# Will this change to a Trainium2 kernel pass its check?

The kernel runs 3 model parts in a row (internlm, longf, tinymoe) on the 8 cores of one Trainium2 chip. It is written with Tile and Bass and kept as a source tree under src/, which a build step joins into one file. The check builds it, runs it in the instruction-level simulator with the race detector on, and compares the outputs with a reference. The source before the change passes.

## The change

~~~diff
--- a/src/common/exchange.py
+++ b/src/common/exchange.py
@@ -7,7 +7,11 @@
         sem = self.handle.sems[self.used]
         self.used += 1
         got = self.handle.remote_dma_broadcast_einops(out, src, remote_sem=sem, **pattern)
-        self.handle.wait_inc(sem, got, acquire=[out])
+        if self.used <= 2:
+            for n in range(8):
+                self.handle.wait_inc(sem, got // 8, block_collective=True, acquire=[out] if n == 7 else [])
+        else:
+            self.handle.wait_inc(sem, got, acquire=[out])
     def gather(self, out, src, pattern, **sizes):
         self._send(out, src, repeat=pattern, sizes=sizes)
     def scatter(self, out, src, pattern, **sizes):
~~~

## Review

The diff splits the wait for the first two exchanges of a handle into eight waits of got // 8 each with block_collective=True. How are used, sems and the handle set in the changed file, and which calls go through _send?

~~~text
$ cat -n src/common/exchange.py | sed -n '1,40p'
1	from contextlib import contextmanager
2	from src.common.types import CHIP
3	class Exchange:
4	    def __init__(self, handle):
5	        self.handle, self.used = handle, 0
6	    def _send(self, out, src, **pattern):
7	        sem = self.handle.sems[self.used]
8	        self.used += 1
9	        got = self.handle.remote_dma_broadcast_einops(out, src, remote_sem=sem, **pattern)
10	        self.handle.wait_inc(sem, got, acquire=[out])
11	    def gather(self, out, src, pattern, **sizes):
12	        self._send(out, src, repeat=pattern, sizes=sizes)
13	    def scatter(self, out, src, pattern, **sizes):
14	        self._send(out, src, rearrange=pattern, sizes=sizes)
15	@contextmanager
16	def exchange(tc, outs, sends, stream=None):
17	    with tc.collective(replica_groups=CHIP, shared_outs=outs, sems=sends, stream=stream) as handle:
18	        yield Exchange(handle)
~~~

Lines 3 to 10 show that used starts at 0 for each Exchange and that every send takes its own semaphore from handle.sems; lines 16 to 18 show the handle comes from tc.collective. Which callers open an exchange, and with which sends and stream?

~~~text
$ grep -rnE 'exchange\(|Exchange|\.gather\(|\.scatter\(|block_collective|tc\.collective|wait_inc' src
src/tinymoe/output.py:13:    link.scatter(plan.parts[:], plan.part[:], "R t (S c) -> S t R c")
src/tinymoe/output.py:17:    link.gather(plan.y_all[:], plan.total[:], "R t c -> S t R c")
src/schedule.py:37:        self.link = self.links.enter_context(exchange(self.k.tc, outs, sends, stream))
src/schedule.py:140:            lambda: (output3.partial(k, p, self.sums, rows), output3.scatter(self.link, p)),
src/schedule.py:141:            lambda: output3.gather(k, self.link, p),
src/internlm/output.py:10:    link.gather(plan.y_all[i][:], y[:], "R t c -> S t R c")
src/internlm/attention.py:34:    link.gather(plan.mix_all[i][:], mix[:], "R e g t -> S e R g t")
src/common/exchange.py:3:class Exchange:
src/common/exchange.py:10:        self.handle.wait_inc(sem, got, acquire=[out])
src/common/exchange.py:16:def exchange(tc, outs, sends, stream=None):
src/common/exchange.py:17:    with tc.collective(replica_groups=CHIP, shared_outs=outs, sems=sends, stream=stream) as handle:
src/common/exchange.py:18:        yield Exchange(handle)
src/longf/near.py:58:    link.scatter(plan.near_parts[:], plan.near_part[:], "R t (S c) -> S t R c")
src/longf/near.py:61:    link.gather(plan.near_sum[:], plan.near_total[:], "R t c -> S t R c")
src/longf/own.py:24:    link.gather(plan.midT_all[:], plan.midT[:], "R p s t -> S p R s t")
src/longf/own.py:38:    link.scatter(plan.parts[:], plan.part[:].rearrange("p r s t -> p r (s t)"), "R p S c -> S p R c")
src/longf/own.py:46:    link.gather(plan.y_rows[:, :], plan.y[:], "R (h t) c -> S (R t) (h c)", h=2)
src/longf/attention.py:55:    link.gather(plan.near_mix_all[:], plan.near_mix[:], "R e t -> S e R t")
src/longf/attention.py:57:    link.scatter(plan.mix_all[:], plan.mix[:], "R e (S t) -> S e R t")
~~~

The grep shows one opener, src/schedule.py:37, and eleven gather or scatter calls on a link in attention, output, near and own files. From line 37: how are outs, sends and stream chosen, and how long does a link last?

~~~text
$ cat -n src/schedule.py | sed -n '1,80p'
1	import re
2	from contextlib import ExitStack
3	from src import score
4	from src.common.exchange import exchange
5	from src.common.pe import keep_warm
6	from src.common.program import Program
7	from src.common.types import F32, P
8	from src.internlm import attention as attention1
9	from src.internlm import loads as loads1
10	from src.internlm import output as output1
11	from src.internlm import qkv as qkv1
12	from src.internlm import tokens as tokens1
13	from src.internlm.config import STEPS as STEPS1
14	from src.internlm.config import TILES as TILES1
15	from src.internlm.plan import Plan as Plan1
16	from src.longf import attention as attention2
17	from src.longf import loads as loads2
18	from src.longf import near, own
19	from src.longf import qkv as qkv2
20	from src.longf import tokens as tokens2
21	from src.longf.plan import Plan as Plan2
22	from src.tinymoe import experts as experts3
23	from src.tinymoe import loads as loads3
24	from src.tinymoe import output as output3
25	from src.tinymoe import tokens as tokens3
26	from src.tinymoe.plan import Plan as Plan3
27	QUARTER = STEPS1 // 4
28	class Schedule:
29	    def __init__(self, k):
30	        self.k, self.core, self.pool_core = k, k.nc.sync.partition_id(), k.nc.gpsimd.partition_id()
31	        self.one, self.two, self.three = Plan1(k), Plan2(k), Plan3(k)
32	        self.links = ExitStack()
33	        self.link = self.mark = None
34	        self.steps = self.internlm() | self.longf() | self.tinymoe()
35	    def connect(self, outs, sends, stream=None):
36	        self.links.close()
37	        self.link = self.links.enter_context(exchange(self.k.tc, outs, sends, stream))
38	    def play(self, words):
39	        for word in words.split():
40	            name, numbers, mark = re.fullmatch(r"([A-Za-z])(\d*)(?:@(\d+))?", word).groups()
41	            self.mark = mark and int(mark)
42	            self.steps[name](*map(int, numbers))
43	    def load(self, loads):
44	        self.k.stream.load(loads, self.mark)
45	    def begin(self):
46	        self.load(loads1.first_loads(self.k, self.one))
47	        self.connect([t[:] for t in self.one.mix_all[:-1] + self.one.y_all[:-1]], 2 * (TILES1 - 1))
48	    def internlm(self):
49	        k, p = self.k, self.one
50	        return {
51	            "I": lambda: self.load(loads1.output_loads(k, p)),
52	            "R": lambda i: tokens1.statistics(k, p, i, self.pool_core),
53	            "F": lambda i: tokens1.flip_tokens(k, p, i),
54	            "G": lambda c: tokens1.fold_gain(k, p, c),
55	            "J": lambda i, q: qkv1.project(k, p, i, range(q * QUARTER, (q + 1) * QUARTER)),
56	            "K": lambda i: qkv1.flip_heads(k, p, i),
57	            "S": lambda i: attention1.weigh(k, p, i),
58	            "T": lambda i: attention1.flip_weights(k, p, i),
59	            "V": lambda i: attention1.mix_values(k, self.link, p, i),
60	            "O": lambda i: output1.project_out(k, self.link, p, i),
61	            "U": lambda i: output1.store_output(k, p, i),
62	        }
63	    def longf(self):
64	        k, p = self.k, self.two
65	        def flip_tokens(j):
66	            tokens2.keep_rows(k, p, self.one, j)
67	            tokens2.flip_tokens(k, p, self.one, j)
68	        def near_links():
69	            last = (self.one.mix_all[-1], self.one.y_all[-1])
70	            self.connect([t[:] for t in (p.near_mix_all, p.near_parts, p.near_sum, *last)], 5, "near")
71	        def last_links():
72	            arrivals = (p.mix_all, p.midT_all, p.parts, self.three.parts, self.three.y_all)
73	            self.connect([t[:] for t in arrivals] + [p.y_rows[:, :]], 6, "last")
74	        group = attention2.near_group()
75	        tile = attention2.tile_group
76	        near_steps = (
77	            lambda: near.begin_projection(k, p, self.one),
78	            lambda: near.end_projection(k, p),
79	            lambda: near.flip_mid(k, p),
80	            lambda: near.lift(k, p),
~~~

The diff's new argument is block_collective, absent from src/ before. Where does lib/ define it and what does it do to wait_inc?

~~~text
$ grep -rnE 'block_collective|def wait_inc' lib/concourse
(library or docs, not printed)
~~~

Line 47 of src/schedule.py opens 2 * (TILES1 - 1) sends, lines 70 and 73 open 5 and 6, so the changed branch takes the first two of each. The library grep pointed to lib/concourse/tile.py, wait_inc at 727 and its argument through 806. Does a blocking wait execute on Pool, and what threshold and ordering do eight waits on one semaphore get?

~~~text
$ cat -n lib/concourse/tile.py | sed -n '727,806p'
(library or docs, not printed)
~~~

Lines 746 to 774 of lib/concourse/tile.py answer yes: a blocking wait executes on Pool and holds that collective's later sends; lines 727 to 806 do not show how partial counts are judged. Which docs lines say whether an executed wait may be met by several senders' increments?

~~~text
$ grep -rnE '(partial|intermediate|ambiguous|different|any|which|prefix|subset).{0,60}(increments|arrivals)|(increments|arrivals).{0,60}(ambiguous|any order|partial|whichever|different|indistinguish)|[Ss]emaphore race' docs
(library or docs, not printed)
~~~

The docs grep decided nothing: its one hit, docs/trainium-docs/trace-analysis.md:557, concerns profiler timing. Still open is the count below the total that several peers can reach, from the got // 8 in the diff. Where in lib/ is the rule on remote_wait_inc counts, and what does remote_dma_broadcast_einops return?

~~~text
$ grep -rnE 'def (remote_wait_inc|remote_dma_broadcast_einops|remote_dma_broadcast)\b|[Ss]emaphore race|(subset|ambiguous|partial|prefix|some) (of )?(the |its |their )?(increments|arrivals|peers|sends)|(met|reached|satisfied) by (other|different|any|another)' lib/concourse
(library or docs, not printed)
~~~

The last search pointed to lib/concourse/bass.py, remote_dma_broadcast_einops at 811 and remote_wait_inc at 848, with declarations at lib/concourse/bass_core_rust.pyi:284 and 350; it did not show the rule on counts. What count does the send return, and how do several waits on one slot accumulate or get checked?

~~~text
$ cat -n lib/concourse/bass_core_rust.pyi | sed -n '325,404p'
(library or docs, not printed)
~~~

The stub shows only signatures: data_deps_only is an optional argument, and neither the returned count nor the rule on partial waits is there. The search also gave lib/concourse/bass.py:811 and 848. What does bass.py say of the send's return value and of remote_wait_inc increments that sum on one slot?

~~~text
$ cat -n lib/concourse/bass.py | sed -n '811,890p'
(library or docs, not printed)
~~~

Lines 811 to 853 of lib/concourse/bass.py forward to Rust and answer neither point. The earlier library grep pointed to lib/concourse/tile.py:952, the handle's own send. What does that method return, 8 times what per-sender count?

~~~text
$ cat -n lib/concourse/tile.py | sed -n '952,1030p'
(library or docs, not printed)
~~~

Lines 988 to 1009 of lib/concourse/tile.py show the count is trigger.ins.remote_sem_inc(), returned whole; its value and how many senders it sums stay unshown. The first src/ grep showed src/internlm/attention.py:34 sending into plan.mix_all. Is that send guarded by a branch per core, and what do the lines around it do?

~~~text
$ cat -n src/internlm/attention.py | sed -n '1,50p'
1	from src.common.evac import copy
2	from src.common.pe import chain, flip
3	from src.common.softmax import softmax
4	from src.common.types import BF16, F32, P
5	from src.internlm.config import HEAD, QUERIES, SCALE
6	BANK_TILES = 4
7	def score(k, plan, i, g):
8	    ring = k.pairs if i < BANK_TILES else k.wide
9	    out = ring.take("score", [P, i + 1, P], F32)
10	    query, keys = plan.qkT[:, i, g, :], plan.qkT[:, :, QUERIES, :]
11	    for first in range(0, i + 1, BANK_TILES):
12	        last = min(first + BANK_TILES, i + 1)
13	        k.nc.tensor.matmul(out[:, first:last, :], lhsT=query, rhs=keys[:, first:last, :], start=True, stop=last <= i)
14	    chain(k.nc, out[:, i, :], [(k.consts.ident[:], k.consts.upto[:])], start=False)
15	    return out
16	def weigh(k, plan, i):
17	    scores = [score(k, plan, i, g)[:].rearrange("t j r -> t (j r)") for g in range(QUERIES)]
18	    tiles = plan.weighted[i] = [plan.weights.take() for _ in range(QUERIES)]
19	    flat = [t[:].rearrange("t j r -> t (j r)")[:, : (i + 1) * P] for t in tiles]
20	    softmax(k.nc, flat, scores, SCALE, plan.small.take()[:])
21	def flip_weights(k, plan, i):
22	    count = i + 1
23	    turned = plan.weightsT.take()
24	    for g, engine in enumerate(("dve", "act")):
25	        bank = k.turns.take("turn", [P, count, P], BF16)
26	        flip(k.nc, bank, [plan.weighted[i][g][:, j, :] for j in range(count)], k.consts.ident)
27	        copy(k.nc, engine, turned[:, :count, g, :], bank[:])
28	    plan.weighted[i] = turned
29	def mix_values(k, link, plan, i):
30	    out = k.mixes.take("mix", [HEAD, QUERIES, P], F32)
31	    chain(k.nc, out[:], [(plan.v[:, j, :], plan.weighted[i][:, j]) for j in range(i + 1)])
32	    mix = plan.mix.take()
33	    copy(k.nc, "act", mix[:], out[:])
34	    link.gather(plan.mix_all[i][:], mix[:], "R e g t -> S e R g t")
~~~

Lines 29 to 34 of src/internlm/attention.py show no branch per core; the wait follows this core's own gather. The open hazard is a count below the total that any peer's arrival may meet. Where does lib/ word the rule or error about unordered increments of a semaphore that is waited on?

~~~text
$ grep -rnE '([Rr]ac(e|es|y)\b.{0,80}([Ss]em|wait|increment))|(([Ss]emaphore|[Ww]ait|increment).{0,80}\b[Rr]ac(e|es|y)\b)|(part|fewer|less|below).{0,40}(arrivals|total|of the peers|whole count)|unordered.{0,40}(increment|wait|sem)' lib/concourse
(library or docs, not printed)
~~~

The last search showed that a SemaphoreRace error exists (lib/concourse/race_detector.py:11) but did not show its rule, and the value of remote_sem_inc() was not printed. The count hazard thus stays open and weighs most. Does the check report that the seven waits below the total can be met by different peers' increments?

## Verdict

1. The change replaces one wait for got with eight waits for got // 8 that execute on Pool, for the first two sends of each link (src/common/exchange.py:5-10; links at src/schedule.py:47, 70, 73).
2. Before, the marker executed nothing and the readers of out waited for the whole count (lib/concourse/tile.py:739-746).
3. Deadlock: a blocking wait holds this collective's later sends (tile.py:746-749). In _send the core's own transfer precedes its waits, and src/internlm/attention.py:29-34 has no branch per core. For that gather the set's own send is thus out before the wait; the other callers were not opened, so this is closed for that gather alone and likely for them.
4. Data: the eighth wait acquires out. If got is a multiple of 8, the sum is the whole count. Its value was not seen (tile.py:1009), so early reading stays open, weighed low.
5. Count: the send touches eight cores (tile.py:988), and the arrivals land on one semaphore. The first seven executed waits stand below the total. Peers' increments are likely unordered among themselves, so a wait for one eighth can be met by whichever peer arrives first. Before, the total needed every arrival. SemaphoreRace exists (lib/concourse/race_detector.py:11); its rule was not read, so this is open.
6. The count weighs most: the detector likely rejects the first partial wait, a semaphore race.

Forecast: semaphore race.

## The check

~~~text
tile_stack_internlm_longf_tinymoe.py: 36 modules, 1160 lines
E   concourse.bass_interp.WorkerRaceCondition: Worker process crashed during simulation: 4 (exit code 1), 7 (exit code 1), 8 (exit code 1)
E   Worker 4 raised bass_rust.SemaphoreRace: Pool (I-657) waits for semaphore $133 collective_0_88 >= 2, which can be met by core 3 (I-652) (incremented it to 2) and also by core 6 (I-652) (incremented it to 4): on hardware the wait may pass after either.
E   (The other workers' errors are in this exception's `raised`, and on stderr.)
1 failed
~~~

## Finding the cause

The check reported SemaphoreRace: worker 4's Pool waits for $133 collective_0_88 >= 2, which core 3's or core 6's increment can meet. The source of the count and the line of the failing wait were not in that message. What does check.log add on the other workers' counts, senders and source lines?

~~~text
$ grep -rnE 'SemaphoreRace|exchange\.py|waits for semaphore' check.log
30:bass_rust.SemaphoreRace: Pool (I-657) waits for semaphore $133 collective_0_88 >= 2, which can be met by core 3 (I-652) (incremented it to 2) and also by core 6 (I-652) (incremented it to 4): on hardware the wait may pass after either.
44:bass_rust.SemaphoreRace: Pool (I-657) waits for semaphore $133 collective_0_88 >= 2, which can be met by core 6 (I-652) (incremented it to 2) and also by core 3 (I-652) (incremented it to 4): on hardware the wait may pass after either.
58:bass_rust.SemaphoreRace: Pool (I-657) waits for semaphore $133 collective_0_88 >= 2, which can be met by core 3 (I-652) (incremented it to 2) and also by core 7 (I-652) (incremented it to 6): on hardware the wait may pass after either.
73:E   Worker 4 raised bass_rust.SemaphoreRace: Pool (I-657) waits for semaphore $133 collective_0_88 >= 2, which can be met by core 3 (I-652) (incremented it to 2) and also by core 6 (I-652) (incremented it to 4): on hardware the wait may pass after either.
~~~

The log lines 30, 44 and 58 answer in part: the same wait, $133 >= 2, failed with core 6 or core 3 first and another core raising the count to 4 or 6; the grep printed no source line. Does one executed wait for the whole count, still blocking the collective for the first two sends, pass the check?

The message names Pool (I-657) waiting for $133 collective_0_88 >= 2, which core 3 can meet by raising it to 2 and core 6 by raising it to 4; check.log:44 shows the two cores in the other order. Worker 4 is core 3, so the message sets this core's own I-652 increment against core 6's, with no order between the two. The added line self.handle.wait_inc(sem, got // 8, block_collective=True, ...) makes eight executed waits where src/common/exchange.py:10 had one announcement of got that executed nothing. The first wait asks for one eighth, likely 2 of 16 as the increments step by 2, and the increment of either named core meets it, so it does not say whose data has arrived. A wait for the whole got needs each arrival.

~~~diff
--- a/src/common/exchange.py
+++ b/src/common/exchange.py
@@ -8,8 +8,7 @@
         self.used += 1
         got = self.handle.remote_dma_broadcast_einops(out, src, remote_sem=sem, **pattern)
         if self.used <= 2:
-            for n in range(8):
-                self.handle.wait_inc(sem, got // 8, block_collective=True, acquire=[out] if n == 7 else [])
+            self.handle.wait_inc(sem, got, block_collective=True, acquire=[out])
         else:
             self.handle.wait_inc(sem, got, acquire=[out])
     def gather(self, out, src, pattern, **sizes):
~~~

The check likely passes: each of the first two sends of a link keeps its executed Pool wait, now for the whole count, which no single peer can meet early. The race on $133 should be gone. A deadlock from the blocking wait holding a later send is the remaining, smaller risk.

~~~text
tile_stack_internlm_longf_tinymoe.py: 36 modules, 1159 lines
Relative error of output 0 in the simulator: 3.731e-03
Relative error of output 1 in the simulator: 7.224e-03
Relative error of output 2 in the simulator: 8.281e-03
1 passed
~~~

## Why

In src/common/exchange.py the change replaced one announcement of got, for the first two sends of each link, by eight executed Pool waits of got // 8. The check stopped with SemaphoreRace: on worker 4, which is core 3, Pool (I-657) waits for $133 collective_0_88 >= 2, which core 3's increment to 2 or core 6's to 4 could meet. With one wait for got, still with block_collective=True and acquire=[out], the check passed. The runs thus point to the split count, not to the blocking; they do not test the later partial waits separately. In these runs, executed waits for eighths of a count that several cores raise failed, while one wait_inc for the whole got held, both as the default marker and with block_collective=True.

Read before the verdict: src/common/exchange.py:1-40, src/schedule.py:1-80, lib/concourse/tile.py:727-806, lib/concourse/bass_core_rust.pyi:325-404, lib/concourse/bass.py:811-890, lib/concourse/tile.py:952-1030, src/internlm/attention.py:1-50.
